# Will this change to a Trainium2 kernel pass its check?

The kernel runs 4 model parts in a row (aimv2, gmlpb, mamba370, rnnt) on the 8 cores of one Trainium2 chip. It is written with Tile and Bass and kept as a source tree under src/, which a build step joins into one file. The check builds it, runs it in the instruction-level simulator with the race detector on, and compares the outputs with a reference. The source before the change passes.

## The change

~~~diff
--- a/src/aimv2/dense.py
+++ b/src/aimv2/dense.py
@@ -38,11 +38,11 @@
         k.act(nc.scalar.activation(k["hf"][:], k["hdt"][:, 1, :], ACT.Exp))
         copied[0].hold(nc.tensor, copied[1])
         k.dve.hold(nc.tensor, ready)
-        first_sums(k, 0, k.bank[4])
-        ready = first_out(k, 0, k.bank[4])
+        halves = [(k.bank[b], slice(256 * i, 256 * i + 256)) for i, b in enumerate((0, 4))]
+        counts = [first_sums(k, 0, bank, cols=cols) for bank, cols in halves]
         turn.tiles([k.bank[b] for b in (5, 7, 3, 6)])
-        warm(k, k.bank[0], 4)
-        ready = dense_in.norm_in(k, ready, [k.bank[4]])
+        warm(k, k.bank[1], 4)
+        ready = dense_in.norm_in(k, [lambda i=i, h=h: first_out(k, 0, *h, counts[i]) for i, h in enumerate(halves)], k.bank[4])
         nc.scalar.preload_act_table_set(GELU)
         for engine, lane in ((nc.scalar, k.act), (nc.scalar, k.act), (nc.vector, k.dve), (nc.vector, k.dve)):
             copied = turn.copy(engine, lane)
--- a/src/aimv2/down.py
+++ b/src/aimv2/down.py
@@ -1,16 +1,16 @@
 from src.common.dims import ABC, ALU, D
 from src.common.section import finished
 TILES = 22
-def first_sums(k, n, bank, lo=0, hi=TILES, last_use=False):
+def first_sums(k, n, bank, lo=0, hi=TILES, cols=slice(0, 512)):
     nc = k.nc
     for f in range(lo, hi):
         k.stream.ready(nc.tensor, f"down{n}{f // 8}")
-        last = nc.tensor.matmul(bank[0:ABC, :], k["hid"][:, f, 0:ABC], k[f"down{n}{f // 8}"][:, f % 8, :], start=f == 0, stop=f == TILES - 1)
+        last = nc.tensor.matmul(bank[0:ABC, cols], k["hid"][:, f, 0:ABC], k[f"down{n}{f // 8}"][:, f % 8, cols], start=f == 0, stop=f == TILES - 1)
     return k.pe(last)
-def first_out(k, n, bank):
-    k.pe.hold(k.nc.vector)
-    cols = slice(512 * n, 512 * n + 512)
-    c = k.dve(k.nc.vector.tensor_tensor(k["y0_0"][:, cols], bank[0:ABC, :], k["x1_0"][:, cols], ALU.add))
+def first_out(k, n, bank, cols=slice(0, 512), count=None):
+    k.pe.hold(k.nc.vector, count)
+    place = slice(512 * n + cols.start, 512 * n + cols.stop)
+    c = k.dve(k.nc.vector.tensor_tensor(k["y0_0"][:, place], bank[0:ABC, cols], k["x1_0"][:, place], ALU.add))
     finished(k, "y0_0", (k.dve, c))
     return c
 def rest_sums(k, bank, lo, hi):
--- a/src/common/norms.py
+++ b/src/common/norms.py
@@ -6,13 +6,11 @@
     act(nc.scalar.activation(out, var, ACT.Ln, bias=k["eps"][0:out.shape[0], :]))
     act.hold(nc.scalar)
     return act(nc.scalar.activation(out, out, ACT.Exp, scale=-0.5))
-def row_stats(k, st, x, n, parts, ready=()):
+def moments(k, out, room, pieces):
     nc, dve = k.nc, k.dve
-    for lane, count in ready:
+    for i, (lane, count, x) in enumerate(pieces):
         lane.hold(nc.vector, count)
-    for i in range(parts):
-        dve(nc.vector.bn_stats(st[0:n, 8 + 6 * i:14 + 6 * i], x[0:n, 512 * i:512 * i + 512]))
+        dve(nc.vector.bn_stats(room[:, 6 * i:6 * i + 6], x))
     dve.hold(nc.vector)
-    c = dve(nc.vector.bn_aggr(st[0:n, 0:2], st[0:n, 8:8 + 6 * parts]))
-    return rstd(k, st[0:n, 2:3], st[0:n, 1:2], [(dve, c)])
+    return dve(nc.vector.bn_aggr(out, room[:, 0:6 * i + 6]))
 
--- a/src/gmlpb/dense_in.py
+++ b/src/gmlpb/dense_in.py
@@ -1,6 +1,6 @@
 from src.common.dims import ABC, ACT, ALU
 from src.common.pe import flip, flip_out
-from src.common.norms import row_stats, rstd
+from src.common.norms import moments, rstd
 from src.common.vectors import column
 from src.gmlpb.config import DIM, HALF, TILE, U_GROUPS
 def _weight(k, f, n):
@@ -10,13 +10,14 @@
         out.append((f"win{f // 1024}", f % 1024, step))
         f, n = f + step, n - step
     return out
-def norm_in(k, ready, banks):
+def norm_in(k, halves, bank):
     nc, dve, act = k.nc, k.dve, k.act
     x, st, xn = k["y0_0"], k["gstats"], k["gxn"]
-    act.hold(nc.vector, row_stats(k, st, x, ABC, 1, [(dve, ready)]))
+    c = moments(k, st[:, 0:2], st[:, 8:20], ((dve, add(), x[:, 256 * i:256 * i + 256]) for i, add in enumerate(halves)))
+    act.hold(nc.vector, rstd(k, st[:, 2:3], st[:, 1:2], [(dve, c)]))
     c = dve(nc.vector.tensor_scalar(xn[:], x[:, 0:DIM], st[:, 0:1], st[:, 2:3], ALU.subtract, ALU.mult))
     dve.hold(nc.tensor, c)
-    view, c = flip(k, banks[0], xn[:], ABC, 4)
+    view, c = flip(k, bank, xn[:], ABC, 4)
     return flip_out(k, k["ghT"][:], view, c, column(k, "gmlpb_g_a0", 8))
 def second_half(k, ready, banks):
     nc, pe, act = k.nc, k.pe, k.act
@@ -33,13 +34,8 @@
         done.append(act(nc.scalar.activation(k["gv"][:, 512 * j:512 * j + 512], ps[0:ABC, :], ACT.Gelu_apprx_tanh)))
     return done
 def norm_second(k, done):
-    nc, act, dve = k.nc, k.act, k.dve
-    v, st = k["gv"], k["gstats"]
-    for j in range(3):
-        act.hold(nc.vector, done[j])
-        dve(nc.vector.bn_stats(st[:, 8 + 6 * j:14 + 6 * j], v[:, 512 * j:512 * j + 512]))
-    dve.hold(nc.vector)
-    return dve(nc.vector.bn_aggr(st[:, 0:2], st[:, 8:26]))
+    st = k["gstats"]
+    return moments(k, st[:, 0:2], st[:, 8:26], ((k.act, done[j], k["gv"][:, 512 * j:512 * j + 512]) for j in range(3)))
 def rstd_second(k, ready):
     st = k["gstats"]
     return rstd(k, st[:, 2:3], st[:, 1:2], [(k.dve, ready)])
--- a/src/rnnt/mlp.py
+++ b/src/rnnt/mlp.py
@@ -1,6 +1,6 @@
 from src.common.dims import ACT, ALU, BF16
 from src.common.pe import mm, warm
-from src.common.norms import rstd
+from src.common.norms import moments, rstd
 from src.common.vectors import column
 HALF = 30
 BANK = (7, 0)
@@ -18,11 +18,8 @@
 def statistics(k, h, count):
     nc, dve, x3, st = k.nc, k.dve, k["x3"], k["rstats"]
     k.pe.hold(nc.vector, count)
-    dve(nc.vector.tensor_tensor(x3[:, h, :], k.bank[BANK[h]][:, 0:128], k["bo"][:], ALU.add))
-    dve.hold(nc.vector)
-    dve(nc.vector.bn_stats(st[:, 8 + 6 * h:14 + 6 * h], x3[:, h, :]))
-    dve.hold(nc.vector)
-    return dve(nc.vector.bn_aggr(st[:, 2 * h:2 * h + 2], st[:, 8 + 6 * h:14 + 6 * h]))
+    c = dve(nc.vector.tensor_tensor(x3[:, h, :], k.bank[BANK[h]][:, 0:128], k["bo"][:], ALU.add))
+    return moments(k, st[:, 2 * h:2 * h + 2], st[:, 8 + 6 * h:14 + 6 * h], [(dve, c, x3[:, h, :])])
 def norm(k):
     nc, pe, act, dve, st = k.nc, k.pe, k.act, k.dve, k["rstats"]
     rows = st[:, 0:4].rearrange("p (h s) -> p s h", s=2)
~~~

## Review

Nothing has been printed yet beyond the diff, which splits the down projection of src/aimv2/dense.py into two column halves on banks 0 and 4. The question here is what surrounds that code: what last wrote and read banks 0 and 4, and which counts are held before the sums start.

~~~text
$ cat -n src/aimv2/dense.py | sed -n '1,75p'
1	from src.aimv2.down import first_out, first_sums
2	from src.aimv2.gate_up import gate_up
3	from src.aimv2.project import norm, project
4	from src.common import vectors
5	from src.common.dims import ACT, GELU, LN_EXP, SILU
6	from src.common.pe import warm
7	from src.common.section import finished, section
8	from src.gmlpb import dense_in
9	from src.gmlpb.loads import constants
10	from src.gmlpb.position import Turn
11	from src.mamba370 import weights
12	ISSUE = {1: "down01", 2: "win1", 3: "win0", 5: "wout1"}
13	def dense(k):
14	    nc = k.nc
15	    with section(k, "aimv2_dense"):
16	        added, c = project(k)
17	        k.pe.hold(nc.sync, c)
18	        rows = constants(k, k.io[0])
19	        k.stream.issue("wpg")
20	        turn = Turn(k)
21	        turn.tiles(k.bank[4:6])
22	        ready = norm(k, added, c)
23	        k.stream.take(nc.vector)
24	        nc.scalar.preload_act_table_set(SILU)
25	        for _ in range(2):
26	            copied = turn.copy(nc.scalar, k.act)
27	        def behind(g):
28	            if g == 0:
29	                vectors.turn(k, k.bank[6:8])
30	            if g in ISSUE:
31	                k.stream.issue(ISSUE[g])
32	            if g == 1:
33	                weights.halves(k)
34	            if 2 <= g <= 4:
35	                weights.fold(k, g - 2)
36	        ready = gate_up(k, ready, behind)
37	        nc.scalar.preload_act_table_set(LN_EXP)
38	        k.act(nc.scalar.activation(k["hf"][:], k["hdt"][:, 1, :], ACT.Exp))
39	        copied[0].hold(nc.tensor, copied[1])
40	        k.dve.hold(nc.tensor, ready)
41	        first_sums(k, 0, k.bank[4])
42	        ready = first_out(k, 0, k.bank[4])
43	        turn.tiles([k.bank[b] for b in (5, 7, 3, 6)])
44	        warm(k, k.bank[0], 4)
45	        ready = dense_in.norm_in(k, ready, [k.bank[4]])
46	        nc.scalar.preload_act_table_set(GELU)
47	        for engine, lane in ((nc.scalar, k.act), (nc.scalar, k.act), (nc.vector, k.dve), (nc.vector, k.dve)):
48	            copied = turn.copy(engine, lane)
49	        k.io[0].hold(nc.tensor, rows)
50	        k.io[0].hold(nc.vector, rows)
51	        done = dense_in.second_half(k, ready, k.bank[0:3])
52	        nc.scalar.preload_act_table_set(LN_EXP)
53	        c = dense_in.norm_second(k, done)
54	        ready = dense_in.rstd_second(k, c)
55	        send = dense_in.scale_second(k, ready)
56	        finished(k, "gvn", (k.dve, send))
57	        nc.scalar.preload_act_table_set(GELU)
58	        banks = [k.bank[b] for b in (3, 6, 7, 5)]
59	        copied[0].hold(nc.tensor, copied[1])
60	        k.act.hold(nc.tensor, done[0])
61	        counts = dense_in.first_half(k, banks)
62	        k.act.hold(nc.tensor, done[2])
63	        turn.tiles(k.bank[0:2])
64	        dense_in.gelu_first(k, counts, banks)
65	        for _ in range(2):
66	            turned = turn.copy(nc.vector, k.dve)
67	        last = warm(k, k.bank[4], 14)
68	        finished(k, ["wposT", "bank0", "bank1"], turned, (k.pe, last))
69	        finished(k, "bank2", (k.act, done[2]), (k.pe, last))
~~~

Lines 41 to 51 of src/aimv2/dense.py show one sum on bank 4, warm on bank 0 and second_half on banks 0 to 2; who used banks 0 and 4 before is not shown there. The question is which lines in src/ use the names that the diff touches, among them the functions row_stats, first_sums, first_out, norm_in and statistics, the parameter last_use and the tile gstats.

~~~text
$ grep -rnE 'row_stats|first_sums|first_out|norm_in\b|last_use|statistics\(|gstats|rstats|y0_0|norm_second' src
src/aimv2/down.py:4:def first_sums(k, n, bank, lo=0, hi=TILES, last_use=False):
src/aimv2/down.py:10:def first_out(k, n, bank):
src/aimv2/down.py:13:    c = k.dve(k.nc.vector.tensor_tensor(k["y0_0"][:, cols], bank[0:ABC, :], k["x1_0"][:, cols], ALU.add))
src/aimv2/down.py:14:    finished(k, "y0_0", (k.dve, c))
src/aimv2/plan.py:35:    "y0_0": (W + 12352, [ABC, DIM], BF16),
src/aimv2/dense.py:1:from src.aimv2.down import first_out, first_sums
src/aimv2/dense.py:41:        first_sums(k, 0, k.bank[4])
src/aimv2/dense.py:42:        ready = first_out(k, 0, k.bank[4])
src/aimv2/dense.py:45:        ready = dense_in.norm_in(k, ready, [k.bank[4]])
src/aimv2/dense.py:53:        c = dense_in.norm_second(k, done)
src/schedule.py:40:        y1, first = outputs.gather(k, ("y1_all", k["y1"][:]), ("y0_first", k["y0_0"][:]))
src/common/norms.py:9:def row_stats(k, st, x, n, parts, ready=()):
src/gmlpb/dense_in.py:3:from src.common.norms import row_stats, rstd
src/gmlpb/dense_in.py:13:def norm_in(k, ready, banks):
src/gmlpb/dense_in.py:15:    x, st, xn = k["y0_0"], k["gstats"], k["gxn"]
src/gmlpb/dense_in.py:16:    act.hold(nc.vector, row_stats(k, st, x, ABC, 1, [(dve, ready)]))
src/gmlpb/dense_in.py:35:def norm_second(k, done):
src/gmlpb/dense_in.py:37:    v, st = k["gv"], k["gstats"]
src/gmlpb/dense_in.py:44:    st = k["gstats"]
src/gmlpb/dense_in.py:48:    v, vn, st = k["gv"], k["gvn"], k["gstats"]
src/gmlpb/plan.py:15:    "gstats": (W + 52768, [ABC, 32], F32),
src/gmlpb/dense_out.py:4:from src.mamba370.own import norm_in
src/gmlpb/dense_out.py:25:        c = dve(nc.vector.tensor_tensor(y[:], k.bank[5][0:ABC, :], k["y0_0"][:, 0:512], ALU.add))
src/gmlpb/dense_out.py:28:        finished(k, "send4", (dve, norm_in(k, c, k.bank[6])))
src/gmlpb/spatial.py:1:from src.aimv2.down import first_sums
src/gmlpb/spatial.py:30:        first_sums(k, 1, k.bank[7], 0, 8)
src/mamba370/sequence.py:1:from src.aimv2.down import first_out, first_sums, rest_sums
src/mamba370/sequence.py:39:        first_sums(k, 1, k.bank[7], 8)
src/mamba370/sequence.py:67:        first_out(k, 1, k.bank[7])
src/mamba370/own.py:7:def norm_in(k, ready, bank):
src/rnnt/last.py:36:                statistics(k, 0, half[0])
src/rnnt/mlp.py:18:def statistics(k, h, count):
src/rnnt/mlp.py:19:    nc, dve, x3, st = k.nc, k.dve, k["x3"], k["rstats"]
src/rnnt/mlp.py:27:    nc, pe, act, dve, st = k.nc, k.pe, k.act, k.dve, k["rstats"]
src/rnnt/mlp.py:100:    statistics(k, 1, residual(k, 1, ready))
src/rnnt/plan.py:23:    "rstats": (W + 59680, [128, 24], F32),
~~~

The diff makes gate_up the code ahead of the new write to bank 0. The question is which banks src/aimv2/gate_up.py writes, who reads them last, and what the count it returns covers.

~~~text
$ cat -n src/aimv2/gate_up.py | sed -n '1,70p'
1	from src.aimv2.config import HID_GROUPS
2	from src.common.dims import ACT, ALU, OWN
3	from src.common.lanes import Ring
4	def _weight(k, which, f):
5	    if f < 20:
6	        name = f"{('gate', 'up')[which]}{f // 4}"
7	        return name, k[name][:, :, 128 * (f % 4):128 * (f % 4) + 128]
8	    return "gu5", k["gu5"][:, which, :, 128 * (f - 20):128 * (f - 20) + 128]
9	def gate_up(k, ready, behind):
10	    nc, pe, act, dve = k.nc, k.pe, k.act, k.dve
11	    h2T, hid = k["h2T"], k["hid"]
12	    banks = Ring([(k.bank[2 * i], k.bank[2 * i + 1]) for i in range(2)])
13	    for lane, c in ready:
14	        lane.hold(nc.tensor, c)
15	    read, sg_read = {}, {}
16	    for g, (f0, cnt) in enumerate(HID_GROUPS):
17	        pair = banks.take(nc.tensor)
18	        for which in range(2):
19	            for i in range(cnt):
20	                name, w = _weight(k, which, f0 + i)
21	                k.stream.ready(nc.tensor, name)
22	                for kt in range(8):
23	                    last = nc.tensor.matmul(pair[which][:, OWN * i:OWN * i + OWN], w[:, kt, :], h2T[:, kt, :], start=kt == 0, stop=kt == 7)
24	            c = pe(last)
25	            for i in range(cnt):
26	                f = f0 + i
27	                if f % 4 == 3 and f < 20 or f == 21:
28	                    name, _ = _weight(k, which, f)
29	                    if name != "gu5" or which:
30	                        k.stream.release(name, pe, c)
31	            read[which] = c
32	        sg = k[f"sg{g % 2}"]
33	        view = [p[:, 0:OWN * cnt].rearrange("p (i t) -> p i t", t=OWN) for p in pair]
34	        pe.hold(nc.scalar, read[0])
35	        if g >= 2:
36	            dve.hold(nc.scalar, sg_read[g - 2])
37	        c = act(nc.scalar.activation(sg[:, 0:cnt], view[0], ACT.Silu))
38	        act.hold(nc.vector, c)
39	        pe.hold(nc.vector, read[1])
40	        sg_read[g] = dve(nc.vector.tensor_tensor(hid[:, f0:f0 + cnt], sg[:, 0:cnt], view[1], ALU.mult))
41	        banks.give((act, c), (dve, sg_read[g]))
42	        behind(g)
43	    return dve.n
~~~

Lines 12 and 33 to 43 of gate_up.py show Silu (line 37) reading one bank of each pair in banks 0 to 3, the vector product (line 40) reading the other, and dve.n returned (line 43). Hazards now named: bank 0 still read, y0_0 finished twice, stream.ready repeated, counts of the later first_out, gstats overlap, engine order. The question is how common/section.py treats a second finished.

~~~text
$ cat -n src/common/section.py | sed -n '1,80p'
1	from contextlib import contextmanager
2	@contextmanager
3	def section(k, name):
4	    for lane in k.lanes:
5	        lane.restart()
6	    k.stream.restart()
7	    k.used, k.early, done = {}, {}, {}
8	    with k.tc.tile_critical(name=name, done=done):
9	        yield
10	        ends = [(lane, lane.n) for lane in k.lanes if lane.n and lane not in k.loose]
11	        for tensor_name, tensor in k.used.items():
12	            for lane, count in k.early.get(tensor_name, ends):
13	                done.setdefault((lane.sem, count), []).append(tensor[:])
14	        for lane in k.lanes:
15	            if lane.n:
16	                done.setdefault((lane.sem, lane.n), [])
17	    k.used = None
18	def finished(k, names, *at):
19	    for n in [names] if isinstance(names, str) else names:
20	        k.early[n] = at
21	def behind(k):
22	    t = k["scrap"]
23	    k.dve(k.nc.vector.memset(t[0:1, 0:1], 0.0))
24	    k.act(k.nc.scalar.copy(t[32:33, 0:1], k["eps"][32:33, :]))
25	    if k.pool.n:
26	        k.pool.hold(k.nc.gpsimd)
27	        k.pool(k.nc.gpsimd.memset(t[64:65, 0:1], 0.0))
~~~

Line 20 of section.py shows finished overwriting the entry, so the second count stands. The callers of first_sums also include gmlpb/spatial.py line 30 and mamba370/sequence.py line 39, with no keyword last_use in any printed call. The question is how src/common/lanes.py defines the lane call, hold with a None count and an older count, and Ring.

~~~text
$ cat -n src/common/lanes.py | sed -n '1,80p'
1	class Lane:
2	    def __init__(self, tc, name):
3	        self.sem, self.n, self.seen = tc.alloc_semaphore(name), 0, {}
4	    def restart(self):
5	        self.n, self.seen = 0, {}
6	    def __call__(self, inst, by=1):
7	        inst.then_inc(self.sem, by)
8	        self.n += by
9	        return self.n
10	    def dma(self, inst):
11	        return self(inst, 16)
12	    def hold(self, engine, count=None):
13	        count = self.n if count is None else count
14	        if count > self.seen.get(engine.engine, 0):
15	            engine.wait_ge(self.sem, count)
16	            self.seen[engine.engine] = count
17	class Ring:
18	    def __init__(self, items):
19	        self.items, self.turn = list(items), -1
20	        self.credit = [None] * len(self.items)
21	    def take(self, *engines):
22	        self.turn += 1
23	        credit = self.credit[self.turn % len(self.items)]
24	        for lane, count in credit or ():
25	            for engine in engines:
26	                lane.hold(engine, count)
27	        return self.items[self.turn % len(self.items)]
28	    def give(self, *credit):
29	        self.credit[self.turn % len(self.items)] = credit
~~~

lanes.py lines 13 to 16 show None meaning the current n, and an older count skipped when a larger one was seen. first_sums calls k.stream.ready for each f, and the change now runs that loop twice over the same names. The question is where the stream class and its ready, release, take and issue are defined.

~~~text
$ grep -rnE 'class |def (ready|release|take|issue|give|tiles|copy|warm|flip|flip_out|finished)\b|"down|down0|f"down' src
src/aimv2/down.py:7:        k.stream.ready(nc.tensor, f"down{n}{f // 8}")
src/aimv2/down.py:8:        last = nc.tensor.matmul(bank[0:ABC, :], k["hid"][:, f, 0:ABC], k[f"down{n}{f // 8}"][:, f % 8, :], start=f == 0, stop=f == TILES - 1)
src/aimv2/down.py:20:            k.stream.ready(nc.tensor, f"down{n}{f // 8}")
src/aimv2/down.py:21:            last = nc.tensor.matmul(bank[D * n:D * n + D, :], k["hid"][:, f, ABC:ABC + D], k[f"down{n}{f // 8}"][:, f % 8, :], start=f == 0, stop=f == TILES - 1)
src/aimv2/norm.py:8:class Norm:
src/aimv2/dense.py:12:ISSUE = {1: "down01", 2: "win1", 3: "win0", 5: "wout1"}
src/aimv2/scores.py:4:class Scores:
src/aimv2/loads.py:14:DOWN = [[(f"down{n}{j}", [128, 8, 512], _down(n, j, cnt)) for j, cnt in enumerate((8, 8, 6))] for n in range(2)]
src/aimv2/attend.py:4:class Attend:
src/common/section.py:18:def finished(k, names, *at):
src/common/kit.py:4:class Banks:
src/common/kit.py:13:class Kit:
src/common/arena.py:12:class Arena:
src/common/stream.py:4:class Stream:
src/common/stream.py:15:    def take(self, engine):
src/common/stream.py:25:    def issue(self, upto):
src/common/stream.py:34:    def ready(self, engine, *names):
src/common/stream.py:38:    def release(self, name, lane, count, last=True):
src/common/lanes.py:1:class Lane:
src/common/lanes.py:17:class Ring:
src/common/lanes.py:21:    def take(self, *engines):
src/common/lanes.py:28:    def give(self, *credit):
src/common/pe.py:4:def flip(k, bank, src, n, tiles, width=128):
src/common/pe.py:10:def flip_out(k, out, view, count, cols=None):
src/common/pe.py:18:class Feed:
src/common/pe.py:23:    def take(self, n=1):
src/common/pe.py:37:def warm(k, bank, n, columns=512):
src/gmlpb/dense_out.py:19:        k.stream.issue("down12")
src/gmlpb/position.py:13:class Turn:
src/gmlpb/position.py:16:    def tiles(self, banks):
src/gmlpb/position.py:24:    def copy(self, engine, lane):
src/gmlpb/spatial.py:20:                    k.stream.issue("down10")
src/mamba370/mix.py:3:class Mix:
src/mamba370/project.py:13:class Project:
src/build.py:43:class Module:
src/build.py:112:            self.edit(n.lineno, line.index(n.name.encode(), line.index(b"class " if isinstance(n, ast.ClassDef) else b"def ", n.col_offset) + 4), n.name, self.prefix + n.name)
~~~

The grep pointed to class Stream at src/common/stream.py line 4 and to ready at line 34. The question is whether ready can be repeated for one name, whether it consumes anything, and what makes a down tile be released.

~~~text
$ cat -n src/common/stream.py | sed -n '1,60p'
1	from src.common.arena import RING, SLOT, SLOTS
2	from src.common.lanes import Lane
3	from src.common.section import finished
4	class Stream:
5	    def __init__(self, k, loads, slots):
6	        self.k, self.loads, self.next = k, loads, 0
7	        self.lane = [Lane(k.tc, f"slot{s}") for s in range(SLOTS)]
8	        self.slot = {load[0]: s for load, s in zip(loads, slots, strict=True)}
9	        self.holder, self.freed = {}, set()
10	        self.credit, self.arrival = {}, {}
11	        k.lanes += self.lane
12	        k.loose |= set(self.lane)
13	    def restart(self):
14	        self.credit, self.arrival = {}, {}
15	    def take(self, engine):
16	        name, shape, _ = self.loads[self.next]
17	        s = self.slot[name]
18	        old = self.holder.get(s)
19	        assert old is None or old in self.freed, f"{name} would overwrite {old}, which is still in use"
20	        for lane, count in self.credit.pop(s, ()):
21	            lane.hold(engine, count)
22	        self.holder[s] = name
23	        self.next += 1
24	        return self.k.place(name, RING + SLOT * s, shape)
25	    def issue(self, upto):
26	        k = self.k
27	        while upto not in self.holder.values() or self.holder[self.slot[upto]] != upto:
28	            name, _, parts = self.loads[self.next]
29	            t, lane = self.take(k.nc.sync), self.lane[self.slot[name]]
30	            for where, src in parts(k):
31	                lane.dma(k.nc.sync.dma_start(out=t[where], in_=src))
32	            self.arrival[name] = lane.n
33	            finished(k, name, (lane, lane.n))
34	    def ready(self, engine, *names):
35	        for name in names:
36	            if name in self.arrival:
37	                self.lane[self.slot[name]].hold(engine, self.arrival[name])
38	    def release(self, name, lane, count, last=True):
39	        s = self.slot[name]
40	        arrived = [(self.lane[s], self.arrival[name])] if name in self.arrival else []
41	        finished(self.k, name, *arrived, (lane, count))
42	        if last:
43	            self.credit[s] = ((lane, count),)
44	            self.freed.add(name)
~~~

The grep pointed to class Turn at src/gmlpb/position.py line 13. The question is which waits tiles and copy emit, because the first_out instructions now stand behind turn.tiles on the build side.

~~~text
$ cat -n src/gmlpb/position.py | sed -n '1,50p'
1	from src.common.dims import A, AB, ABC, BF16
2	def permute(k, tiles):
3	    g = k.nc.gpsimd
4	    for t in tiles:
5	        name = f"wp{t // 4}"
6	        k.stream.ready(g, name)
7	        src, out = k[name][:, t % 4, :], k[f"wpp{t}"]
8	        g.tensor_copy(out[:, :, 0:A].rearrange("p c (i j) -> p c i j", i=10), src[:, 0:480].rearrange("p (i c j) -> p c i j", i=10, c=8))
9	        g.tensor_copy(out[:, :, A:AB], src[:, 480:512].rearrange("p (c r) -> p c r", c=8))
10	        c = k.pool(g.tensor_copy(out[:, :, AB:ABC], src[:, 512:768].rearrange("p (c r) -> p c r", c=8)))
11	        if t % 4 == 3:
12	            k.stream.release(name, k.pool, c)
13	class Turn:
14	    def __init__(self, k):
15	        self.k, self.done, self.open = k, 0, []
16	    def tiles(self, banks):
17	        k = self.k
18	        for bank in banks:
19	            ps, t = bank[:].bitcast(BF16)[0:ABC, 0:768].rearrange("p (c t) -> p c t", c=8), self.done
20	            for c in range(8):
21	                last = k.nc.tensor.transpose(ps[:, c], k[f"wpp{t}"][:, c, :], k["ident"][0:ABC, 0:ABC])
22	            self.open.append((t, ps, k.pe(last)))
23	            self.done += 1
24	    def copy(self, engine, lane):
25	        k = self.k
26	        t, ps, count = self.open.pop(0)
27	        k.pe.hold(engine, count)
28	        copy = engine.copy if engine is k.nc.scalar else engine.tensor_copy
29	        return lane, lane(copy(k["wposT"][:, :, ABC * t:ABC * t + ABC], ps))
~~~

The diff reorders nothing in project, but bank 0 and bank 4 may have been touched there. The question is which banks src/aimv2/project.py uses and who reads them.

~~~text
$ cat -n src/aimv2/project.py | sed -n '1,60p'
1	from src.common.dims import ABC, ACT, ALU, D
2	from src.common.pe import flip
3	from src.common.norms import rstd
4	from src.common.section import finished
5	def project(k):
6	    nc, pe, dve = k.nc, k.pe, k.dve
7	    x0, x1 = k["x1_0"], k["x1_1"]
8	    out = []
9	    for n in range(2):
10	        for h in range(8):
11	            k.stream.ready(nc.tensor, f"wo{h // 4}")
12	            last = nc.tensor.matmul(k.bank[n][0:ABC, :], k["recv1a"][:, h, :], k[f"wo{h // 4}"][:, h % 4, 512 * n:512 * n + 512], start=h == 0, stop=h == 7)
13	        pe.hold(nc.vector, pe(last))
14	        cols = slice(512 * n, 512 * n + 512)
15	        out.append(dve(nc.vector.tensor_tensor(x0[:, cols], k.bank[n][0:ABC, :], k["xo_0"][:, cols], ALU.add)))
16	    for h in range(8):
17	        for n in range(2):
18	            last = nc.tensor.matmul(k.bank[2][D * n:D * n + D, :], k["recv1b"][:, h, :], k[f"wo{h // 4}"][:, h % 4, 512 * n:512 * n + 512], start=h == 0, stop=h == 7)
19	    c = pe(last)
20	    for j in range(2):
21	        k.stream.release(f"wo{j}", pe, c)
22	    return out, c
23	def norm(k, added, c):
24	    nc, pe, act, dve, st = k.nc, k.pe, k.act, k.dve, k["stats2"]
25	    x0, x1, h0, h1 = k["x1_0"], k["x1_1"], k["h2_0"], k["h2_1"]
26	    for n in range(2):
27	        dve.hold(nc.scalar, added[n])
28	        cols = slice(512 * n, 512 * n + 512)
29	        act(nc.scalar.activation(h0[:, cols], x0[:, cols], ACT.Square, scale=1 / 32, accum_out=st[0:ABC, n:n + 1]))
30	    act.hold(nc.vector)
31	    total = dve(nc.vector.tensor_tensor(st[0:ABC, 2:3], st[0:ABC, 0:1], st[0:ABC, 1:2], ALU.add))
32	    ready = rstd(k, st[0:ABC, 3:4], st[0:ABC, 2:3], [(dve, total)])
33	    pe.hold(nc.vector, c)
34	    added1 = dve(nc.vector.tensor_tensor(x1[:], k.bank[2][:], k["xo_1"][:], ALU.add))
35	    act.hold(nc.vector, ready)
36	    scaled = [dve(nc.vector.scalar_tensor_tensor(h0[:, 512 * n:512 * n + 512], x0[:, 512 * n:512 * n + 512], st[0:ABC, 3:4], k["gm_0"][:, 512 * n:512 * n + 512],
37	                                                 ALU.mult, ALU.mult)) for n in range(2)]
38	    dve.hold(nc.scalar, added1)
39	    dve_fold = act(nc.scalar.activation(h1[:], x1[:], ACT.Square, scale=1 / 32, accum_out=st[:, 4:5]))
40	    act.hold(nc.tensor, dve_fold)
41	    c = pe(nc.tensor.matmul(k.bank[3][:, 0:1], k["fold"][:], st[:, 4:5], start=True, stop=True))
42	    ready = rstd(k, st[:, 5:6], k.bank[3][:, 0:1], [(pe, c)])
43	    h2T = k["h2T"]
44	    for n in range(2):
45	        dve.hold(nc.tensor, scaled[n])
46	        view, c = flip(k, k.bank[6 + n], h0[:, 512 * n:512 * n + 512], ABC, 4)
47	        pe.hold(nc.scalar, c)
48	        first = act(nc.scalar.copy(h2T[:, 4 * n:4 * n + 4, 0:ABC], view))
49	    act.hold(nc.vector, ready)
50	    c = dve(nc.vector.scalar_tensor_tensor(h1[:], x1[:], st[:, 5:6], k["gm_1"][:], ALU.mult, ALU.mult))
51	    dve.hold(nc.tensor, c)
52	    finished(k, ["xo_0", "xo_1", "gm_0", "gm_1"], (dve, c))
53	    view, c = flip(k, k.bank[0], h1[:], 128, 4)
54	    pe.hold(nc.vector, c)
55	    for n in range(2):
56	        last = nc.vector.tensor_copy(h2T[:, 4 * n:4 * n + 4, ABC:ABC + D], view[:, :, D * n:D * n + D])
57	    return [(act, first), (dve, dve(last))]
~~~

The lines close bank reuse: gate_up, Turn and project readers stand behind the dve and copied holds. A new hazard appeared: y0_0 and gstats are now written while the second half of the sums still reads hid and down tiles. The question is whether src/aimv2/plan.py places y0_0 over any of them.

~~~text
$ cat -n src/aimv2/plan.py | sed -n '1,60p'
1	from src.aimv2.config import DIM, T, TILES
2	from src.common.arena import CONST, EXTRA, RECV
3	from src.common.arena import WORK as W
4	from src.common.dims import ABC, BF16, D, F32, OWN
5	XN, PT = 4, 8
6	PLAN = {
7	    "hT": (W, [128, 8, T], BF16),
8	    "wqkv": (W + 20480, [128, 8, 3, 128], BF16),
9	    "qT": (W + 26624, [128, T], BF16),
10	    "kT": (W + 29184, [128, T], BF16),
11	    "v": (W + 31744, [128, 10, 132], BF16),
12	    "garows": (W + 34400, [8, 128], BF16),
13	    "ga": (W + 34400 + 256, [128, 8], F32),
14	    "stats1": (W + 34688, [128, 2, 16], F32),
15	    "junk": (W + 34816, [128, DIM], BF16),
16	    **{f"xn{i}": (W + 36864 + 2048 * i, [128, DIM], BF16) for i in range(XN)},
17	    **{f"xt{i}": (W + 45056 + 2048 * i, [128, DIM], BF16) for i in range(TILES)},
18	    **{f"pT{i}": (W + 38912 + 1024 * i, [128, 512], BF16) for i in range(PT)},
19	    "diag": (W + 47104, [128, 4, 128], BF16),
20	    "nmb0": (W + 48128, [128, 512], BF16),
21	    "nmb1": (W + 49152, [128, 512], BF16),
22	    "mixn": (W + 50176, [128, 4, 128], BF16),
23	    "send1a": (RECV + 14848, [128, 8, ABC], BF16),
24	    "send1b": (EXTRA + 6144, [128, 8, D], BF16),
25	    "mx": (CONST + 5216, [128, 10, 4], F32),
26	    "nm": (CONST + 5376, [128, 10], F32),
27	    "rinv": (CONST + 5440, [128, 12], F32),
28	    "recv1a": (RECV, [128, 8, ABC], BF16),
29	    "recv1b": (RECV + 1536, [128, 8, D], BF16),
30	    "x1_0": (W, [ABC, DIM], F32),
31	    "x1_1": (W + 4096, [128, 512], F32),
32	    "h2_0": (W + 6144, [ABC, DIM], BF16),
33	    "h2_1": (W + 8192, [128, 512], BF16),
34	    "h2T": (W + 9216, [128, 8, OWN], BF16),
35	    "y0_0": (W + 12352, [ABC, DIM], BF16),
36	    "y0_1": (W + 14400, [128, 512], BF16),
37	    "stats2": (W + 15424, [128, 16], F32),
38	    "hid": (W + 32768, [128, 22, OWN], BF16),
39	    "sg0": (W + 39808, [128, 3, OWN], BF16),
40	    "sg1": (W + 40768, [128, 3, OWN], BF16),
41	    "xo_0": (W + 59136, [ABC, DIM], BF16),
42	    "xo_1": (W + 61184, [128, 512], BF16),
43	    "gm_0": (W + 62208, [ABC, DIM], BF16),
44	    "gm_1": (W + 64256, [128, 512], BF16),
45	}
~~~

The grep showed gstats at W + 52768 in src/gmlpb/plan.py line 15. The question is which tiles lie near it in that plan, with which offsets and shapes.

~~~text
$ cat -n src/gmlpb/plan.py | sed -n '1,50p'
1	from src.common.arena import EXTRA, RECV
2	from src.common.arena import WORK as W
3	from src.common.dims import ABC, BF16, CORES, F32
4	from src.gmlpb.config import DIM, HALF, T
5	WPP = [W + 12352, W + 13888, W + 16640, W + 18176, *(EXTRA + 1536 * i for i in range(4))]
6	PLAN = {
7	    **{f"wpp{i}": (WPP[i], [ABC, CORES, ABC], BF16) for i in range(8)},
8	    "y1": (W + 15552, [ABC, DIM], BF16),
9	    "wposT": (W + 20480, [ABC, CORES, T], BF16),
10	    "gs": (W + 41728, [ABC, HALF], BF16),
11	    "bs": (W + 44800, [ABC, HALF], BF16),
12	    "brow": (W + 47872, [128, HALF], BF16),
13	    "gxn": (W + 50976, [ABC, DIM], BF16),
14	    "ghT": (W + 52000, [128, 4, ABC], BF16),
15	    "gstats": (W + 52768, [ABC, 32], F32),
16	    "gv": (W + 52896, [ABC, HALF], BF16),
17	    "send3_0": (W + 52896, [ABC, CORES, ABC], BF16),
18	    "send3_1": (W + 54432, [ABC, CORES, ABC], BF16),
19	    "prod": (W + 55968, [ABC, 16, ABC], BF16),
20	    "gvn": (W + 59040, [ABC, HALF], BF16),
21	    "uT": (W + 62112, [ABC, 16, ABC], BF16),
22	    "recv2": (RECV + 2560, [ABC, CORES, 192], BF16),
23	    "recv3_0": (RECV + 5632, [ABC, CORES, ABC], BF16),
24	    "recv3_1": (RECV + 7168, [ABC, CORES, ABC], BF16),
25	}
~~~

Stream.take places tiles at RING + SLOT * s from src/common/arena.py, so the down tiles lie there. The question is the values of RING, SLOT, SLOTS and W.

~~~text
$ cat -n src/common/arena.py | sed -n '1,70p'
1	from concourse import mybir
2	from src.common.dims import BF16, F32
3	KB = 1024
4	TOTAL = 206 * KB
5	CONST = 0
6	RECV = 6 * KB
7	WORK = 22 * KB
8	RING = 86 * KB
9	SLOT = 8 * KB
10	SLOTS = 14
11	EXTRA = RING + SLOT * SLOTS
12	class Arena:
13	    def __init__(self, nc):
14	        self.nc = nc
15	        self.slab = nc.alloc_sbuf_tensor("arena", [128, TOTAL], mybir.dt.uint8)
16	        self.base = 16512
17	        self.bank = [nc.alloc_psum_tensor(f"bank{b}", [128, 512], F32) for b in range(8)]
18	    def place(self, name, offset, shape, dtype=BF16):
19	        return self.nc.alloc_sbuf_tensor_at(name, list(shape), dtype, offset=self.base + offset)
~~~

y0_0 spans W+12352 to W+14400, hid starts at W+32768, gstats is W+52768 to W+52896 and the ring starts 64 KB above WORK, so none meets hid or down tiles. wpp0 at W+12352 and wpp1 at W+13888 share bytes with y0_0, so each reader of wpp tiles matters. Transposes of wpp0 and wpp1 run before gate_up and PE order plus the pe holds put y0_0 behind them. The question is whether the check agrees that the changed kernel passes.

## Verdict

1. The change splits the dense down sums into columns 0 to 255 on bank 0 and 256 to 511 on bank 4, lets DVE add and measure half 0 while PE sums half 1, and moves warm to bank 1.
2. Banks 0 and 1: gate_up.py lines 37 to 43 make DVE wait for Silu, and PE holds the returned dve.n at dense.py line 40. project.py line 56 reads bank 0 on DVE earlier. Closed. Bank 4: copied at line 39 covers its ACT copies.
3. Bank 0 is rewritten by second_half only after PE holds the DVE count of xn in norm_in, later than both first_out reads; the same hold guards the flip on bank 4.
4. Counts: first_out holds counts[i]; lanes.py line 13 keeps None as the current n for sequence.py line 67. The lambdas run inside norm_in, before counts is rebound at line 61.
5. The heaviest risk is y0_0 and gstats written while PE still reads hid and down tiles. y0_0 is W+12352 to W+14400, gstats W+52768 to W+52896, hid W+32768 to W+39808, and the ring starts at W+65536. wpp0 and wpp1 share bytes with y0_0, but their transposes precede the sums on PE. Closed.
6. moments keeps the DVE hold before bn_aggr; room 8 to 20 fits two equal pieces. stream.ready may repeat. finished keeps the later DVE count. The exact bn_aggr arithmetic was not read; equal pieces make wrong values unlikely.

Forecast: passes.

## The check

~~~text
tile_stack_aimv2_gmlpb_mamba370_rnnt.py: 50 modules, 1958 lines
Relative error of output 0 in the simulator: 3.386e-03
Relative error of output 1 in the simulator: 5.366e-03
Relative error of output 2 in the simulator: 7.170e-03
Relative error of output 3 in the simulator: 8.448e-03
1 passed
~~~

## What the pass rests on

The check passed with four relative errors from 3.386e-03 to 8.448e-03, which agrees with the verdict. Bank 0 now holds the finished half 0 sum while PE continues without a hold on DVE, and warm was moved to bank 1. The question is whether putting warm back on bank 0 makes the race detector report a conflict with the first_out read.

The choice of bank 1 for warm keeps PE away from bank 0 while DVE reads the half 0 sum there. In first_out, DVE waits for counts[0], but PE waits for no DVE count between first_sums and the hold on xn in norm_in, which comes after warm. With warm on bank 0, its matmuls overwrite the columns 0 to 255 that tensor_tensor reads, with nothing ordering the write after the read. The kernel should fail with a data race on bank 0.

~~~diff
--- a/src/aimv2/dense.py
+++ b/src/aimv2/dense.py
@@ -41,7 +41,7 @@
         halves = [(k.bank[b], slice(256 * i, 256 * i + 256)) for i, b in enumerate((0, 4))]
         counts = [first_sums(k, 0, bank, cols=cols) for bank, cols in halves]
         turn.tiles([k.bank[b] for b in (5, 7, 3, 6)])
-        warm(k, k.bank[1], 4)
+        warm(k, k.bank[0], 4)
         ready = dense_in.norm_in(k, [lambda i=i, h=h: first_out(k, 0, *h, counts[i]) for i, h in enumerate(halves)], k.bank[4])
         nc.scalar.preload_act_table_set(GELU)
         for engine, lane in ((nc.scalar, k.act), (nc.scalar, k.act), (nc.vector, k.dve), (nc.vector, k.dve)):
~~~

The build likely succeeds and the run likely stops with RaceCondition on bank0, between a PE matmul of warm, called at src/aimv2/dense.py, and the DVE tensor_tensor of first_out in src/aimv2/down.py.

~~~text
tile_stack_aimv2_gmlpb_mamba370_rnnt.py: 50 modules, 1958 lines
E   concourse.bass_interp.WorkerRaceCondition: Worker process crashed during simulation: 1 (exit code 1), 2 (exit code 1), 3 (exit code 1), 4 (exit code 1), 5 (exit code 1), 6 (exit code 1), 7 (exit code 1), 8 (exit code 1)
E   Worker 1 raised bass_rust.PsumBankConflict: PSUM bank conflict (core 0): PE WRITE(bank0) and the earlier DVE READ(bank0) both use PSUM bank 0, partitions 0-31, and nothing orders them: the earlier instruction is DVE instruction #135 and engine PE is only synchronized with DVE instructions through #134. Two engines may not access one 2048-byte PSUM bank within the same 32-partition quadrant at the same time, reads included and whether or not their bytes overlap (here partitions 0-95 on DVE and 0-127 on PE): the bank is one single-ported RAM per partition and the hardware does not arbitrate. On trn2 the NEFF runs to completion and NRT reports TRAINIUM_NC_ERROR_TYPE_PSUM_COLLISION (NRT_EXEC_COMPLETED_WITH_ERR, code 1004), a colliding read can return corrupted data and a colliding Activation or DVE write is mostly dropped; measured for every pairing of a PE write, an Activation read or write and a DVE read or write in one block, clean across quadrants and across banks. Order the two with a semaphore wait, or put them on different banks. (neuron-cc's scheduler fences such pairs, in a 
E   Prior Instruction I-1933 : DVE TensorTensor wait:S[pe]>=124 out=[dt.bfloat16@timed_kernel/y0_0_1929_set:[[1024, 96], [1, 256]]] in=[dt.float32@bank0_set:[[512, 96], [1, 256]], dt.float32@timed_kernel/x1_0_1224_set:[[1024, 96], [1, 256]]] op=AluOpType.add  update:S[dve]++1 layer=timed_kernel
E   Current Instruction I-1925 :  PE Matmult out=[dt.float32@bank0_set:[[512, 128], [1, 512]]] in=[dt.bfloat16@timed_kernel/ones_101_set:[[128, 128], [0, 512]], dt.bfloat16@timed_kernel/ones_101_set:[[128, 128], [1, 128]]] start_tensor_calc=True stop_tensor_calc=True tile_size=(128, 128) tile_position=(0, 0)  layer=timed_kernel
E   Prior READ AP: PhysicalAccessPattern(ap=[[512, 96], [1, 256]], offset=0, dtype=dt.float32, dynamic_ap_info=None, memref='bank0', memsetref='bank0_set', shape_register=None, bass_ap=None)
E   Current WRITE AP: PhysicalAccessPattern(ap=[[512, 128], [1, 512]], offset=0, dtype=dt.float32, dynamic_ap_info=None, memref='bank0', memsetref='bank0_set', shape_register=None, bass_ap=None)
E   Prior Instruction Traceback:
E     File "test_sim_stack_aimv2_gmlpb_mamba370_rnnt.py", line 1161, in test_tile_stack_aimv2_gmlpb_mamba370_rnnt
E       _rtest()
E     File "test_sim_stack_aimv2_gmlpb_mamba370_rnnt.py", line 867, in test_tile_stack_aimv2_gmlpb_mamba370_rnnt
E       _ret = tile_stack_aimv2_gmlpb_mamba370_rnnt_kernel(tc, ins, outs)
E     File "src/main.py:26, in tile_stack_aimv2_gmlpb_mamba370_rnnt_kernel
E       schedule__run(k)
E     File "src/schedule.py:29, in schedule__run
E       aimv2_dense__dense(k)
E     File "src/aimv2/dense.py:45, in aimv2_dense__dense
E       ready = gmlpb_dense_in__norm_in(k, [lambda i=i, h=h: aimv2_down__first_out(k, 0, *h, counts[i]) for i, h in enumerate(halves)], k.bank[4])
E     File "src/gmlpb/dense_in.py:16, in gmlpb_dense_in__norm_in
E       c = common_norms__moments(k, st[:, 0:2], st[:, 8:20], ((dve, add(), x[:, 256 * i:256 * i + 256]) for i, add in enumerate(halves)))
E     File "src/common/norms.py:11, in common_norms__moments
E       for i, (lane, count, x) in enumerate(pieces):
E     File "src/gmlpb/dense_in.py:16, in <genexpr>
E       c = common_norms__moments(k, st[:, 0:2], st[:, 8:20], ((dve, add(), x[:, 256 * i:256 * i + 256]) for i, add in enumerate(halves)))
E     File "src/aimv2/dense.py:45, in <lambda>
E       ready = gmlpb_dense_in__norm_in(k, [lambda i=i, h=h: aimv2_down__first_out(k, 0, *h, counts[i]) for i, h in enumerate(halves)], k.bank[4])
E     File "src/aimv2/down.py:13, in aimv2_down__first_out
E       c = k.dve(k.nc.vector.tensor_tensor(k["y0_0"][:, place], bank[0:common_dims__ABC, cols], k["x1_0"][:, place], common_dims__ALU.add))
E   Current Instruction Traceback:
E     File "test_sim_stack_aimv2_gmlpb_mamba370_rnnt.py", line 1161, in test_tile_stack_aimv2_gmlpb_mamba370_rnnt
E       _rtest()
E     File "test_sim_stack_aimv2_gmlpb_mamba370_rnnt.py", line 867, in test_tile_stack_aimv2_gmlpb_mamba370_rnnt
E       _ret = tile_stack_aimv2_gmlpb_mamba370_rnnt_kernel(tc, ins, outs)
E     File "src/main.py:26, in tile_stack_aimv2_gmlpb_mamba370_rnnt_kernel
E       schedule__run(k)
E     File "src/schedule.py:29, in schedule__run
E       aimv2_dense__dense(k)
E     File "src/aimv2/dense.py:44, in aimv2_dense__dense
E       common_pe__warm(k, k.bank[0], 4)
E     File "src/common/pe.py:39, in common_pe__warm
E       last = k.nc.tensor.matmul(bank[:, 0:columns], k["ones"][:], k["ones"][:, 0:1].to_broadcast([128, columns]), start=True, stop=True)
E   (The other workers' errors are in this exception's `raised`, and on stderr.)
1 failed
~~~

## Why

The changed src/aimv2/dense.py sums half 0 on bank 0 and half 1 on bank 4. In first_out, DVE waits on the pe semaphore for each half's count; PE takes no hold on DVE between the sums and norm_in's hold on xn, and the warm call at line 44 runs in that gap. With this warm on bank 1 the check passed; with only its bank put back to 0, worker 1 raised PsumBankConflict between its matmul and first_out's read of bank 0. The two runs isolate the bank of this warm, not the per-half counts or moments.

The warm at dense.py line 44 held on a bank that first_out did not read in that section (bank 0 before the change, bank 1 after it), and failed on bank 0 once first_out read bank 0 with nothing ordering the write after that read.

Read before the verdict: src/aimv2/dense.py:1-75, src/aimv2/gate_up.py:1-70, src/common/section.py:1-80, src/common/lanes.py:1-80, src/common/stream.py:1-60, src/gmlpb/position.py:1-50, src/aimv2/project.py:1-60, src/aimv2/plan.py:1-60, src/gmlpb/plan.py:1-50, src/common/arena.py:1-70.
